# Will this change to a Trainium2 kernel pass its check?

The kernel runs 3 model parts in a row (unet, mamba780, pythia1b) on the 8 cores of one Trainium2 chip. It is written with Tile and Bass and kept as a source tree under src/, which a build step joins into one file. The check builds it, runs it in the instruction-level simulator with the race detector on, and compares the outputs with a reference. The source before the change passes.

## The change

~~~diff
--- a/src/common/consts.py
+++ b/src/common/consts.py
@@ -30,6 +30,7 @@
     g.affine_select(out=by_group, in_=by_group, compare_op=OP.not_equal, fill=1.0, base=0, pattern=[[0, 4], [-1, 4], [0, 8]], channel_multiplier=1)
     g.memset(s.identf[:], 0.0)
     diagonal(nc, s.identf[:], 128, 1.0)
+    g.memset(s.ones[:], 1.0)
     g.memset(s.mhalf[:], -0.5)
     g.memset(s.epsc[:, 0:1], 0.0)
     g.memset(s.epsc[:, 1:2], 1e-6)
@@ -49,7 +50,6 @@
 def third(k):
     nc, s = k.nc, k.s
     g = nc.gpsimd
-    g.memset(s.ones[:], 1.0)
     g.memset(s.onesf[:], 1.0)
     g.memset(s.negmask[:], 0.0)
     g.affine_select(out=s.negmask[:], in_=s.negmask[:], compare_op=OP.is_ge, fill=NEG, base=0, pattern=[[1, 128]], channel_multiplier=-1)
--- a/src/common/exchange.py
+++ b/src/common/exchange.py
@@ -1,6 +1,6 @@
 from contextlib import contextmanager
 from src.common.types import GROUP
-LOCAL = 2
+LOCAL = 3
 @contextmanager
 def opened(k, outs, pieces):
     with k.tc.collective(replica_groups=GROUP, shared_outs=outs, sems=pieces + LOCAL) as cc:
--- a/src/common/stream.py
+++ b/src/common/stream.py
@@ -6,11 +6,17 @@
         for dst, src in parts:
             k.nc.sync.dma_start(out=dst, in_=src).then_inc(k.ring[slot], 16)
         done[(k.ring[slot], 16 * len(parts))] = [tensor[:]]
-def now(k, name, loads, queue=None):
-    done, q = {}, queue or k.nc.sync
+def now(k, name, loads):
+    done = {}
     with k.tc.tile_critical(name=name, done=done):
-        for slot, tensor, parts in loads:
+        issue(k, done, loads)
+def start(k, x, vectors, weights):
+    done = {}
+    with k.tc.tile_critical(name="first_loads", done=done):
+        issue(k, done, x)
+        for slot, tensor, parts in vectors:
             for dst, src in parts:
-                q.dma_start(out=dst, in_=src).then_inc(k.ring[slot], 16)
+                k.nc.scalar.dma_start(out=dst, in_=src).then_inc(k.ring[slot], 16)
             done[(k.ring[slot], 16 * len(parts))] = [tensor[:]]
+        issue(k, done, weights, [(k.ring[slot], 16 * len(parts))])
 
--- /dev/null
+++ b/src/common/warm.py
@@ -0,0 +1,5 @@
+def warm(k, n, bank):
+    for _ in range(n):
+        m = k.nc.tensor.matmul(k.bank(bank), lhsT=k.s.ident[:], rhs=k.s.ones[:, 0:1].broadcast_to([128, 512]), start=True, stop=True)
+    m.then_inc(k.pe, 1)
+
--- a/src/loads.py
+++ b/src/loads.py
@@ -10,9 +10,10 @@
 def by_chunk(w, src):
     return [(w[:], src.rearrange("(c p) n -> p c n", p=128))]
 def start(k):
+    return [(0, k.s.xt, [(k.s.xt[:], k.i["unet_x"][:, :].rearrange("(a p) c -> p a c", p=128))])]
+def first(k):
     s, i = k.s, k.i
-    return [(0, s.xt, [(s.xt[:], i["unet_x"][:, :].rearrange("(a p) c -> p a c", p=128))]),
-            (1, s.wc1, taps(s.wc1, i["unet_w_c1"])),
+    return [(1, s.wc1, taps(s.wc1, i["unet_w_c1"])),
             (2, s.kn, [(s.kn[:], i["pythia1b_k_past"][:, 0].rearrange("b s e -> s b e"))])]
 def conv0(k):
     s, i = k.s, k.i
@@ -26,21 +27,18 @@
             (6, s.wo0, [(s.wo0[:], by_head[0])]), (7, s.wo1, [(s.wo1[:], by_head[1])])]
 def qkv(k):
     s, i = k.s, k.i
-    return [(8, s.wdt, repeated(s.wdt, i["mamba780_w_dt"][:, :])), (9, s.wu, repeated(s.wu, k.own(i["mamba780_w_u"][:, :], 384)))]
+    return [(8, s.wdt, repeated(s.wdt, i["mamba780_w_dt"][:, :])), (9, s.wu, repeated(s.wu, k.own(i["mamba780_w_u"][:, :], 384))),
+            (10, s.wbc, repeated(s.wbc, i["mamba780_w_u"][:, 3072:3328]))]
 def scores(k):
     s, i = k.s, k.i
-    return [(10, s.wbc, repeated(s.wbc, i["mamba780_w_u"][:, 3072:3328])), (11, s.wz, repeated(s.wz, i["mamba780_w_z"][:, :]))]
-def proj(k):
-    s, i = k.s, k.i
-    return [(0, s.wmo, by_chunk(s.wmo, i["mamba780_w_o"][:, :]))]
+    return [(11, s.wz, repeated(s.wz, i["mamba780_w_z"][:, :])), (3, s.pk, by_chunk(s.pk, i["pythia1b_w_k"][:, :])),
+            (4, s.pv, by_chunk(s.pv, i["pythia1b_w_v"][:, :])), (0, s.wmo, by_chunk(s.wmo, i["mamba780_w_o"][:, :]))]
 def project(k):
     s, i = k.s, k.i
-    return [(1, s.pup, by_chunk(s.pup, i["pythia1b_w_up"][:, :])), (3, s.pk, by_chunk(s.pk, i["pythia1b_w_k"][:, :]))]
+    return [(1, s.pup, by_chunk(s.pup, i["pythia1b_w_up"][:, :])), (2, s.po, by_chunk(s.po, i["pythia1b_w_o"][:, :]))]
 def tail(k):
     s, i = k.s, k.i
-    return [(4, s.pv, by_chunk(s.pv, i["pythia1b_w_v"][:, :])), (5, s.val, [(s.val[:], i["pythia1b_v_past"][:, 0].rearrange("b s e -> s b e"))])]
+    return [(5, s.val, [(s.val[:], i["pythia1b_v_past"][:, 0].rearrange("b s e -> s b e"))])]
 def down(k, first, last):
     return [(6 + n, k.s.pdown, [(k.s.pdown[:, 2 * n : 2 * n + 2, :], k.i["pythia1b_w_down"][256 * n : 256 * n + 256, :].rearrange("(c p) n -> p c n", p=128))]) for n in range(first, last)]
-def norm(k):
-    return [*down(k, 1, 4), (0, k.s.po, by_chunk(k.s.po, k.i["pythia1b_w_o"][:, :]))]
 
--- a/src/mamba/intake.py
+++ b/src/mamba/intake.py
@@ -2,27 +2,37 @@
 from src.common.types import FN, OP
 from src.mamba.config import CHUNKS, CUT, D, EPS, ORDER, OUT, T, UH
 def chunk(s, c):
-    return getattr(s, f"xf{c % 5}")[:, c // 5, :] if c < 10 else s.xe[:, c - 10, :]
+    return getattr(s, f"xf{c % 5}")[:, c // 5, :]
+def prepare(k):
+    g, s = k.nc.gpsimd, k.s
+    g.memset(s.sel5[:], 0.0)
+    g.affine_select(out=s.sel5[:], in_=s.sel5[:], compare_op=OP.not_equal, fill=1.0, base=0, pattern=[[-1, 5], [1, 128]], channel_multiplier=-5)
+    g.memset(s.u[:, :, UH - 3 : UH], 0.0)
+    g.memset(s.ones96[:], 1.0)
 def local_moves(k):
     nc, s = k.nc, k.s
-    nc.gpsimd.memset(s.u[:, :, UH - 3 : UH], 0.0)
-    nc.gpsimd.memset(s.ones96[:], 1.0)
-    for c in ORDER[0:10]:
-        n = 26 if c < 6 else 25
-        nc.sync.dma_start(out=s.xe[c // 2 : 5 * (n - 1) + c // 2 + 1 : 5, c % 2, :], in_=chunk(s, c)[0:n])
     nc.sync.dma_start(out=k.y0d[:, 1280:1536], in_=k.y0d[:, 0:256])
     mine = bass.ds(k.pid * OUT, OUT)
     nc.sync.dma_start(out=s.xres24[:], in_=k.y0d[CUT:T, mine])
     nc.sync.dma_start(out=s.xres[:], in_=k.y0d[0:T, mine].rearrange("(a p) c -> p a c", p=128))
     nc.sync.dma_start(out=k.o[0][:, :], in_=k.y0d[:, 0:1280])
+def repeat(k):
+    for n in range(2):
+        for a in range(5):
+            m = k.nc.tensor.matmul(k.bank(n, 128, T), lhsT=k.s.sel5[:, a, :], rhs=chunk(k.s, 2 * a + n)[0:26], start=a == 0, stop=a == 4)
+        m.then_inc(k.pe, 1)
 def gains(k):
     for i, c in enumerate(ORDER):
-        k.nc.vector.tensor_scalar(k.s.xg[:, c, :], chunk(k.s, c), k.s.gamf[:, c : c + 1], None, OP.mult).then_inc(k.dve, 1)
+        if c >= 10:
+            k.nc.vector.wait_ge(k.pe, i)
+        k.nc.vector.tensor_scalar(k.s.xg[:, c, :], chunk(k.s, c) if c < 10 else k.bank(c - 10, 128, T), k.s.gamf[:, c : c + 1], None, OP.mult).then_inc(k.dve, 1)
 def squares(k):
     for i, c in enumerate(ORDER):
         if i >= 4:
             k.nc.scalar.wait_ge(k.pe, i - 3)
-        k.nc.scalar.activation(k.s.sq[:, i % 4, :], chunk(k.s, c), FN.Square).then_inc(k.act, 1)
+        if c >= 10:
+            k.nc.scalar.wait_ge(k.dve, i + 1)
+        k.nc.scalar.activation(k.s.sq[:, i % 4, :], chunk(k.s, c) if c < 10 else k.bank(c - 10, 128, T), FN.Square).then_inc(k.act, 1)
 def summed(k, i):
     k.nc.tensor.wait_ge(k.act, i + 1)
     for tt in range(3):
--- a/src/mamba/plan.py
+++ b/src/mamba/plan.py
@@ -9,7 +9,7 @@
     *[(f"xf{n}", "late", 2560 + 1536 * n, (128, 2, 384), BF) for n in range(5)],
     *[(f"mgall{n}", "late", 6144 * (n % 2), (128, 8, 384), BF) for n in range(3)],
     ("xg", "act", 0, (128, 12, 384), BF),
-    ("xe", "act", 9216, (128, 2, 384), BF),
+    ("sel5", "act", 9216, (26, 5, 128), BF),
     ("act5", "act", 10752, (128, 5, 384), BF),
     ("gate", "act", 14592, (128, 3, 384), BF),
     ("rbc", "act", 16896, (128, 384), F32),
--- a/src/mamba/project.py
+++ b/src/mamba/project.py
@@ -4,9 +4,9 @@
 from src.mamba.config import CHUNKS, CUT, ORDER, T, TAIL, UH
 BANK = (4, 5, 0, 1, 4)
 CONV = (2, 7, 6, 2, 7)
-READY = (11, 12, 16, 18, 21)
+READY = (13, 14, 18, 20, 23)
 SCALED = (15, 16, 17, 18, 26)
-DONE = (19, 20, 22, 23, 25)
+DONE = (21, 22, 24, 25, 27)
 CONV_FREE = (0, 0, 0, 15, 16)
 def taps(k):
     for t in range(5):
@@ -28,6 +28,8 @@
             m = t.matmul(k.bank(CONV[n], 128, T), lhsT=s.dtap[:, n, j, :], rhs=s.u[:, n, UH - 3 + j : UH - 3 + j + T], start=j == 0, stop=j == 3)
         m.then_inc(k.pe, 1)
     for i, c in enumerate(ORDER):
+        if i == 10:
+            intake.repeat(k)
         t.wait_ge(k.dve, i + 1)
         last = [tile(0, c, i), tile(1, c, i), t.matmul(k.bank(6, 96, T), lhsT=s.wdt96[:, c, :], rhs=s.xg[:, c, :], start=i == 0, stop=i == CHUNKS - 1)]
         if i == CHUNKS - 1:
@@ -36,6 +38,7 @@
         if i:
             intake.summed(k, i - 1)
     intake.summed(k, CHUNKS - 1)
+    t.wait_ge(k.act, 12)
     whole(2)
     intake.spread(k)
     whole(3)
@@ -55,14 +58,14 @@
         v.wait_ge(k.pe, READY[n])
         v.tensor_mul(s.u[:, n, UH : UH + T], k.bank(BANK[n], 128, T), s.rbc[:]).then_inc(k.dve, 1)
     intake.gains(k)
-    intake.root(k, pe=15, dve=12)
+    intake.root(k, pe=17, dve=12)
     v.wait_ge(k.act, 13)
     v.tensor_mul(s.rem[:], k.bank(6, 96, T), s.rbc[0:96]).then_inc(k.dve, 1)
     for n in range(4):
         scaled(n)
     steps.running_sum(k, act=14, dve=18)
     scaled(4)
-    v.wait_ge(k.pe, 24)
+    v.wait_ge(k.pe, 26)
     v.tensor_tensor(s.gate24[:], k.bank(5, 128, 3 * TAIL).rearrange("p (n t) -> p n t", n=3), s.rbc[:, CUT:T].unsqueeze(1).broadcast_to([128, 3, TAIL]), OP.mult).then_inc(k.dve, 1)
 def scalar_engine(k):
     s, a = k.s, k.nc.scalar
@@ -70,7 +73,7 @@
         a.wait_ge(k.pe, DONE[n])
         a.activation(s.act5[:, n, :], k.bank(CONV[n], 128, T), FN.Silu).then_inc(k.act, 1)
     intake.squares(k)
-    a.wait_ge(k.pe, 17)
+    a.wait_ge(k.pe, 19)
     a.copy(s.rbc[:], k.bank(3, 128, T)).then_inc(k.act, 1)
     steps.positive(k, dve=14)
     for n in range(4):
@@ -80,10 +83,10 @@
     silu(4)
 def project(k, loads):
     s = k.s
-    x = [getattr(s, f"xf{n}")[:] for n in range(5)] + [s.xe[:]]
-    done = {(k.pe, 25): [s.wu[:], s.wbc[:], s.wz[:], s.wdt96[:], s.dtap[:], s.ones[:], s.identf[:], s.u[:], s.sq[:], s.rt[:], s.xg[:], *k.whole(*range(8))],
-            (k.act, 20): [*x, s.act5[:], s.gate24[:], s.dtv[:], s.sq[:], s.rbc[:], s.dtc[:], *k.whole(2, 6, 7)],
-            (k.dve, 27): [*x, s.xg[:], s.gamf[:], s.u[:], s.rem[:], s.run[:], s.parts[:], s.hi[:], s.rt[:], s.rbc[:], s.gate24[:], s.ones96[:], s.dtc[:], *k.whole(0, 4, 5, 6, 7)],
+    x = [getattr(s, f"xf{n}")[:] for n in range(5)] + [s.sel5[:]]
+    done = {(k.pe, 27): [*x, s.wu[:], s.wbc[:], s.wz[:], s.wdt96[:], s.dtap[:], s.ones[:], s.identf[:], s.u[:], s.sq[:], s.rt[:], s.xg[:], *k.whole(*range(8))],
+            (k.act, 20): [*x[:5], s.act5[:], s.gate24[:], s.dtv[:], s.sq[:], s.rbc[:], s.dtc[:], *k.whole(0, 2, 6, 7)],
+            (k.dve, 27): [*x[:5], s.xg[:], s.gamf[:], s.u[:], s.rem[:], s.run[:], s.parts[:], s.hi[:], s.rt[:], s.rbc[:], s.gate24[:], s.ones96[:], s.dtc[:], *k.whole(0, 4, 5, 6, 7)],
             (k.pool, 1): [s.rt[:], s.mhalf[:]]}
     with k.tc.tile_critical(name="mamba_project", done=done):
         stream.issue(k, done, loads, [(k.dve, 10)])
--- a/src/schedule.py
+++ b/src/schedule.py
@@ -9,8 +9,7 @@
         mamba(k)
         pythia(k)
 def unet(k):
-    stream.now(k, "first_loads", loads.start(k))
-    stream.now(k, "unet_vectors", vectors.residues(k), k.nc.scalar)
+    stream.start(k, loads.start(k), vectors.residues(k), loads.first(k))
     consts.first(k)
     consts.second(k)
     k.read_index()
@@ -30,8 +29,9 @@
     u_at.attend(k, loads.scores(k))
     steps.prepare(k)
     vectors.turn_pythia(k)
+    m_in.prepare(k)
     cache.turn_keys(k, 8, 12, (4, 5))
-    proj.output(k, loads.proj(k))
+    proj.output(k)
 def mamba(k):
     m_in.local_moves(k)
     m_pr.project(k, loads.project(k))
@@ -43,7 +43,7 @@
     ssd.gate(k, 2)
     ssd.grams(k)
 def pythia(k):
-    p_in.norm(k, loads.norm(k))
+    p_in.norm(k, loads.down(k, 1, 4))
     for a in range(2):
         ssd.pair(k, a)
         m_out.send(k, a)
--- a/src/unet/conv.py
+++ b/src/unet/conv.py
@@ -2,6 +2,7 @@
 from src.common.groupnorm import constants, scale_and_bias
 from src.common.types import FN, OP
 from src.common.vectors import UNET
+from src.common.warm import warm
 from src.unet.config import BIAS, SCALE, T, TAPS
 from src.unet.intake import pieces, silu
 ORDER = (1, 0, 2)
@@ -40,8 +41,8 @@
     h, out = pieces(k, src), pieces(k, dst)
     with exchange.opened(k, [p[:] for p in out], 5) as cc:
         used = [*constants(s), *k.whole(0, 2, 7)]
-        done = {(k.pe, 9): [w[:], *(p[:] for p in h), s.qsel[:], s.vrow_u[:], s.rsel[:], s.pb[:], *([s.ident[:], s.x0a[:], s.x0q[:], s.x0b[:]] if which else [])],
-                (k.pool, 1): used}
+        done = {(k.pe, 9): [w[:], *(p[:] for p in h), s.qsel[:], s.vrow_u[:], s.rsel[:], s.pb[:], *([s.x0a[:], s.x0q[:], s.x0b[:]] if which else [])],
+                (k.pe, 10): [s.ident[:], s.ones[:], *k.whole(6)], (k.pool, 1): used}
         if which:
             done |= {(k.dve, 12): [s.hla[:], *used], (k.act, 4): [s.hlb[:], s.x1a[:], s.x1b[:], s.pb[:], *used]}
         else:
@@ -52,6 +53,7 @@
             a.wait_ge(k.pe, 5)
             a.copy(s.pb[:], k.bank(2)).then_inc(k.act, 1)
             scale_and_bias(k, (1, k.bank(1, 128, 128), 6), (0, k.bank(0), 8), vg, vb, pe=8, dve=0, pool=0)
+            warm(k, 14, 6)
             if which:
                 a.wait_ge(k.pe, 7)
                 a.copy(s.x1b[:], k.bank(3, 32)).then_inc(k.act, 1)
--- a/src/unet/intake.py
+++ b/src/unet/intake.py
@@ -2,6 +2,7 @@
 from src.common.groupnorm import constants, scale_and_bias
 from src.common.types import FN
 from src.common.vectors import UNET, turn_residues
+from src.common.warm import warm
 from src.unet.config import BIAS, SCALE, T
 def pieces(k, which):
     return [getattr(k.s, f"h{which}{n}") for n in range(5)]
@@ -17,7 +18,7 @@
     out = pieces(k, "a")
     with exchange.opened(k, [p[:] for p in out], 5) as cc:
         used = [*constants(s), *k.whole(0, 2, 7)]
-        done = {(k.pe, 5): [s.xt[:], s.ident[:], s.vrow_u[:]], (k.act, 3): [s.x0a[:], s.x0b[:], s.x0q[:]], (k.act, 4): [s.hla[:]], (k.act, 5): [s.hlb[:], *used], (k.dve, 12): [*used, *k.whole(6)], (k.pool, 1): used}
+        done = {(k.pe, 5): [s.xt[:], s.vrow_u[:]], (k.pe, 6): [s.ident[:], s.ones[:], *k.whole(6)], (k.act, 3): [s.x0a[:], s.x0b[:], s.x0q[:]], (k.act, 4): [s.hla[:]], (k.act, 5): [s.hlb[:], *used], (k.dve, 12): used, (k.pool, 1): used}
         with k.tc.tile_critical(name="unet_intake", done=done):
             for g in range(4):
                 m = t.matmul(k.bank(1, 128, 128)[32 * g : 32 * g + 32], lhsT=s.xt[:, g, 4:160:5], rhs=s.ident[:], start=True, stop=True)
@@ -34,6 +35,7 @@
                 nc.scalar.wait_ge(sem, count)
                 nc.scalar.copy(dst[:], src).then_inc(k.act, 1)
             scale_and_bias(k, (1, k.bank(1, 128, 128), 1), (0, k.bank(0), 2), UNET.index("g_r1"), UNET.index("b_r1"), pe=4, dve=0, pool=0, vectors=4)
+            warm(k, 18, 6)
             silu(k, (11, 12))
         exchange.gather(k, cc, exchange.channels(out, s.hla, s.hlb, T))
 
--- a/src/unet/plan.py
+++ b/src/unet/plan.py
@@ -31,9 +31,9 @@
     ("negm", "act", 39040, (128, 12), BF),
     ("rec", "act", 39072, (128, 12), F32),
     ("vaug", "act", 39168, (128, 4, 3, 66), BF),
-    ("y0a", "act", 33408, (128, 512), BF),
-    ("y0b", "act", 34432, (32, 512), BF),
-    ("y0tok", "act", 35456, (128, 4, 160), BF),
+    ("y0b", "w_unet", 12288, (32, 512), BF),
+    ("y0tok", "w_unet", 13312, (128, 4, 160), BF),
+    ("y0a", "w_unet", 14592, (128, 512), BF),
     ("pt0", "late", 2560, (128, 4, 512), BF),
     ("pt1", "late", 6656, (128, 4, 512), BF),
     ("mixtok0", "w_unet", 0, (128, 4, 64), BF),
--- a/src/unet/proj.py
+++ b/src/unet/proj.py
@@ -1,8 +1,8 @@
-from src.common import exchange, stream
+from src.common import exchange
 from src.common.types import OP
 from src.common.vectors import UNET
 from src.unet.config import T
-def output(k, loads):
+def output(k):
     nc, s = k.nc, k.s
     t, v, a = nc.tensor, nc.vector, nc.scalar
     steps = [(s.wos[:, i, :], s.mixs_all[:].rearrange("p r f -> p (r f)")[:, i * T : i * T + T]) for i in range(4)]
@@ -13,7 +13,6 @@
         done = {(k.pe, 2): [s.wos[:], s.wo0[:], s.wo1[:], s.mixs_all[:], s.mix0_all[:], s.mix1_all[:]], (k.pe, 5): [s.qsel[:], s.pb[:], s.ident[:]],
                 (k.dve, 1): [s.y0a[:]], (k.dve, 2): [s.y0b[:], s.x1a[:], s.x1b[:], s.uvec[:], *k.whole(0, 2)], (k.act, 3): [s.y0tok[:], s.pb[:], *k.whole(2, 4, 5)]}
         with k.tc.tile_critical(name="unet_proj", done=done):
-            stream.issue(k, done, loads, [(k.pe, 1)])
             for lo, hi in ((0, 4), (4, 12), (12, 20)):
                 for n in range(lo, hi):
                     m = t.matmul(k.bank(2)[32 * (n % 4) : 32 * (n % 4) + 32], lhsT=steps[n][0][:, 4:160:5], rhs=steps[n][1], start=n < 4, stop=n >= 16)
~~~

## Review

The change moves tiles and loads, adds warm-up matmuls and shifts semaphore counts. In what order do the stages run, and which stages follow unet_proj and the moved load calls?

~~~text
$ cat -n src/schedule.py | sed -n '1,59p'
1	from src import loads
2	from src.common import consts, stream, vectors
3	from src.mamba import intake as m_in, output as m_out, project as m_pr, ssd, steps, tail as m_tail
4	from src.pythia import cache, heads, intake as p_in, output as p_out
5	from src.unet import attention as u_at, conv, intake as u_in, proj, qkv as u_qkv
6	def run(k):
7	    with k.tc.manual_schedule():
8	        unet(k)
9	        mamba(k)
10	        pythia(k)
11	def unet(k):
12	    stream.now(k, "first_loads", loads.start(k))
13	    stream.now(k, "unet_vectors", vectors.residues(k), k.nc.scalar)
14	    consts.first(k)
15	    consts.second(k)
16	    k.read_index()
17	    stream.now(k, "unet_biases", vectors.heads(k))
18	    u_in.intake(k)
19	    conv.first(k, loads.conv0(k))
20	    stream.now(k, "mamba_vectors", vectors.mamba(k))
21	    consts.third(k)
22	    vectors.turn_heads(k)
23	    cache.turn_keys(k, 0, 4, (4, 5))
24	    conv.second(k, loads.conv1(k))
25	    stream.now(k, "pythia_vectors", vectors.pythia(k))
26	    vectors.turn_mamba(k)
27	    m_pr.taps(k)
28	    cache.turn_keys(k, 4, 8, (4, 5))
29	    u_qkv.project(k, loads.qkv(k))
30	    u_at.attend(k, loads.scores(k))
31	    steps.prepare(k)
32	    vectors.turn_pythia(k)
33	    cache.turn_keys(k, 8, 12, (4, 5))
34	    proj.output(k, loads.proj(k))
35	def mamba(k):
36	    m_in.local_moves(k)
37	    m_pr.project(k, loads.project(k))
38	    m_tail.tail(k, loads.tail(k))
39	    ssd.gate(k, 0)
40	    m_out.tail(k, loads.down(k, 0, 1))
41	    p_in.receive(k)
42	    ssd.gate(k, 1)
43	    ssd.gate(k, 2)
44	    ssd.grams(k)
45	def pythia(k):
46	    p_in.norm(k, loads.norm(k))
47	    for a in range(2):
48	        ssd.pair(k, a)
49	        m_out.send(k, a)
50	    m_out.part(k, 0)
51	    ssd.pair(k, 2)
52	    m_out.send(k, 2)
53	    heads.heads(k)
54	    p_in.residual(k)
55	    p_out.down(k)
56	    m_out.part(k, 1)
57	    m_out.part(k, 2)
58	    p_out.finish(k)
59	    m_out.finish(k)
~~~

The order is known from src/schedule.py: unet, mamba, pythia. Which unet tiles lie in w_unet, act and late at the offsets where y0a, y0b and y0tok are now placed?

~~~text
$ cat -n src/unet/plan.py | sed -n '1,45p'
1	from src.common.types import BF, F32
2	TENSORS = [
3	    ("wc1", "w_unet", 0, (128, 3, 10, 160), BF),
4	    ("wc2", "w_unet", 9600, (128, 3, 10, 160), BF),
5	    ("wqkv", "w_unet", 19200, (128, 10, 576), BF),
6	    ("wo0", "w_unet", 30720, (64, 8, 160), BF),
7	    ("wo1", "late", 0, (64, 8, 160), BF),
8	    ("wos", "w_unet", 33280, (64, 4, 160), BF),
9	    *[(f"ha{n}", "act", 2048 * n, (128, 2, 512), BF) for n in range(5)],
10	    *[(f"hb{n}", "act", 10240 + 2048 * n, (128, 2, 512), BF) for n in range(5)],
11	    ("mix0_all", "w_unet", 4096, (64, 8, 512), BF),
12	    ("mix1_all", "act", 10240, (64, 8, 512), BF),
13	    ("mixs_all", "act", 18432, (64, 8, 256), BF),
14	    ("x1a", "act", 22528, (128, 512), F32),
15	    ("x1b", "act", 24576, (32, 512), F32),
16	    ("x0a", "act", 26624, (128, 512), BF),
17	    ("x0b", "act", 27648, (32, 512), BF),
18	    ("x0q", "act", 28672, (128, 128), BF),
19	    ("hla", "act", 28928, (128, 512), BF),
20	    ("hlb", "act", 29952, (32, 512), BF),
21	    ("pb", "act", 30976, (128, 512), BF),
22	    ("qtmp", "act", 30976, (64, 256), F32),
23	    ("nrm", "act", 32000, (128, 32), F32),
24	    ("xt", "act", 32128, (128, 4, 160), BF),
25	    ("q0", "act", 33408, (65, 512), BF),
26	    ("q1", "act", 34432, (65, 512), BF),
27	    ("qs", "act", 35456, (65, 256), BF),
28	    ("k0", "act", 35968, (65, 512), BF),
29	    ("k1", "act", 36992, (65, 512), BF),
30	    ("ks", "act", 38016, (65, 512), BF),
31	    ("negm", "act", 39040, (128, 12), BF),
32	    ("rec", "act", 39072, (128, 12), F32),
33	    ("vaug", "act", 39168, (128, 4, 3, 66), BF),
34	    ("y0a", "act", 33408, (128, 512), BF),
35	    ("y0b", "act", 34432, (32, 512), BF),
36	    ("y0tok", "act", 35456, (128, 4, 160), BF),
37	    ("pt0", "late", 2560, (128, 4, 512), BF),
38	    ("pt1", "late", 6656, (128, 4, 512), BF),
39	    ("mixtok0", "w_unet", 0, (128, 4, 64), BF),
40	    ("mixtok1", "w_unet", 512, (128, 4, 64), BF),
41	    ("mixtoks", "w_unet", 1024, (128, 2, 64), BF),
42	    ("mix0", "w_unet", 1280, (64, 512), BF),
43	    ("mix1", "w_unet", 2304, (64, 512), BF),
44	    ("mixs", "w_unet", 3328, (64, 256), BF),
45	]
~~~

mix0_all ends at 4096 plus 8192 in w_unet, and wc2 spans 9600 to 19200, over the new y0 offsets 12288 to 15616. Which mamba tiles lie in w_unet, act or late there and around sel5?

~~~text
$ cat -n src/mamba/plan.py | sed -n '1,52p'
1	from src.common.types import BF, F32
2	TENSORS = [
3	    ("wz", "w_mamba", 0, (128, 12, 384), BF),
4	    ("wmo", "w_mamba", 9216, (128, 24, 192), BF),
5	    ("wu", "w_mamba", 18432, (128, 12, 384), BF),
6	    ("wbc", "w_mamba", 27648, (128, 12, 256), BF),
7	    ("wdt", "w_mamba", 33792, (128, 12, 6), BF),
8	    ("wdt96", "w_mamba", 33952, (128, 12, 96), BF),
9	    *[(f"xf{n}", "late", 2560 + 1536 * n, (128, 2, 384), BF) for n in range(5)],
10	    *[(f"mgall{n}", "late", 6144 * (n % 2), (128, 8, 384), BF) for n in range(3)],
11	    ("xg", "act", 0, (128, 12, 384), BF),
12	    ("xe", "act", 9216, (128, 2, 384), BF),
13	    ("act5", "act", 10752, (128, 5, 384), BF),
14	    ("gate", "act", 14592, (128, 3, 384), BF),
15	    ("rbc", "act", 16896, (128, 384), F32),
16	    ("parts", "act", 18432, (96, 384), BF),
17	    ("vdt", "act", 19200, (128, 3, 384), BF),
18	    ("gt", "act", 21504, (128, 768), BF),
19	    ("mloc", "act", 23040, (128, 3, 384), BF),
20	    ("xres", "act", 25344, (128, 3, 192), BF),
21	    ("y1", "act", 26496, (128, 3, 192), BF),
22	    ("u", "act", 27648, (128, 5, 400), BF),
23	    ("sq", "act", 31648, (128, 4, 384), BF),
24	    ("dtv", "act", 34720, (96, 384), F32),
25	    ("run", "act", 36256, (96, 384), F32),
26	    ("rem", "act", 37792, (96, 384), F32),
27	    ("hi", "act", 39328, (96, 384), BF),
28	    ("rt", "act", 40096, (128, 8), F32),
29	    ("dtt", "act", 40128, (128, 3, 6), F32),
30	    ("pexp", "act", 40224, (96, 6, 24), BF),
31	    ("gate24", "act", 40512, (128, 3, 24), F32),
32	    ("xres24", "late", 10240, (24, 192), BF),
33	    ("ones96", "late", 10624, (96, 384), F32),
34	    ("g24", "act", 27648, (128, 3, 24), BF),
35	    ("ex24", "act", 27808, (128, 3, 6, 24), BF),
36	    ("m24", "act", 28672, (128, 3, 6, 24), BF),
37	    ("w24", "act", 29536, (128, 3, 24), F32),
38	    ("q24", "act", 29824, (128, 3, 24), BF),
39	    ("mg24", "act", 29984, (128, 3, 24), BF),
40	    ("ss24", "act", 30144, (1, 24), F32),
41	    ("mg24all", "act", 30240, (128, 8, 72), BF),
42	    ("ss24all", "act", 31392, (8, 24), F32),
43	    ("y1t", "act", 31488, (24, 192), BF),
44	    ("r24", "act", 31872, (24, 2), F32),
45	    ("dx", "act", 27648, (128, 2, 768), BF),
46	    ("mm", "act", 30720, (128, 2, 768), BF),
47	    ("wtmp", "act", 33792, (128, 384), F32),
48	    ("msq", "act", 35328, (128, 384), BF),
49	    ("ssrow", "act", 36096, (128, 3), F32),
50	    ("ssall", "act", 36128, (128, 8, 3), F32),
51	    ("r2", "act", 36224, (128, 6), F32),
52	]
~~~

A hazard is now named: sel5 at act 9216 plus 5*128*2 bytes ends at 10496 over mix1_all from 10240. In unet_proj, which instruction reads mix1_all?

~~~text
$ cat -n src/unet/proj.py | sed -n '1,48p'
1	from src.common import exchange, stream
2	from src.common.types import OP
3	from src.common.vectors import UNET
4	from src.unet.config import T
5	def output(k, loads):
6	    nc, s = k.nc, k.s
7	    t, v, a = nc.tensor, nc.vector, nc.scalar
8	    steps = [(s.wos[:, i, :], s.mixs_all[:].rearrange("p r f -> p (r f)")[:, i * T : i * T + T]) for i in range(4)]
9	    steps += [(w[:, r, :], mix[:, r, :]) for w, mix in ((s.wo0, s.mix0_all), (s.wo1, s.mix1_all)) for r in range(8)]
10	    xf = [getattr(s, f"xf{n}") for n in range(5)]
11	    rows = k.y0d[:, 0:1280].rearrange("(a p) c -> p a c", p=128)
12	    with exchange.opened(k, [*(p[:] for p in xf), rows], 6) as cc:
13	        done = {(k.pe, 2): [s.wos[:], s.wo0[:], s.wo1[:], s.mixs_all[:], s.mix0_all[:], s.mix1_all[:]], (k.pe, 5): [s.qsel[:], s.pb[:], s.ident[:]],
14	                (k.dve, 1): [s.y0a[:]], (k.dve, 2): [s.y0b[:], s.x1a[:], s.x1b[:], s.uvec[:], *k.whole(0, 2)], (k.act, 3): [s.y0tok[:], s.pb[:], *k.whole(2, 4, 5)]}
15	        with k.tc.tile_critical(name="unet_proj", done=done):
16	            stream.issue(k, done, loads, [(k.pe, 1)])
17	            for lo, hi in ((0, 4), (4, 12), (12, 20)):
18	                for n in range(lo, hi):
19	                    m = t.matmul(k.bank(2)[32 * (n % 4) : 32 * (n % 4) + 32], lhsT=steps[n][0][:, 4:160:5], rhs=steps[n][1], start=n < 4, stop=n >= 16)
20	                if hi == 20:
21	                    m.then_inc(k.pe, 1)
22	                for n in range(lo, hi):
23	                    for q in range(4):
24	                        m = t.matmul(k.bank(0)[32 * q : 32 * q + 32], lhsT=steps[n][0][:, q:160:5], rhs=steps[n][1], start=n == 0, stop=n == 19)
25	            m.then_inc(k.pe, 1)
26	            a.wait_ge(k.pe, 1)
27	            a.copy(s.pb[:], k.bank(2)).then_inc(k.act, 1)
28	            t.wait_ge(k.act, 1)
29	            t.matmul(k.bank(1, 32), lhsT=s.qsel[:], rhs=s.pb[:], start=True, stop=True).then_inc(k.pe, 1)
30	            for tile, (y, x1, ps) in enumerate(((s.y0a, s.x1a, k.bank(0)), (s.y0b, s.x1b, k.bank(1, 32)))):
31	                v.wait_ge(k.pe, 2 + tile)
32	                v.scalar_tensor_tensor(y[:], ps, s.uvec[0 : ps.shape[0], UNET.index("b_o"), tile : tile + 1], x1[:], OP.add, OP.add).then_inc(k.dve, 1)
33	            t.wait_ge(k.dve, 1)
34	            for g in range(4):
35	                m = t.matmul(k.bank(4, 128, 128, g * 128), lhsT=s.y0a[:, g * 128 : g * 128 + 128], rhs=s.ident[:], start=True, stop=True)
36	            m.then_inc(k.pe, 1)
37	            t.wait_ge(k.dve, 2)
38	            for g in range(4):
39	                m = t.matmul(k.bank(5, 128, 32, 32 * g), lhsT=s.y0b[:, g * 128 : g * 128 + 128], rhs=s.ident[0:32, 0:32], start=True, stop=True)
40	            m.then_inc(k.pe, 1)
41	            tok = s.y0tok[:].rearrange("p g (m r) -> p g r m", r=5)
42	            a.wait_ge(k.pe, 4)
43	            for g in range(4):
44	                m = a.copy(tok[:, g, 0:4, :], k.bank(4, 128, 128, g * 128).rearrange("p (r m) -> p r m", r=4))
45	            m.then_inc(k.act, 1)
46	            a.wait_ge(k.pe, 5)
47	            a.copy(tok[:, :, 4, :], k.bank(5, 128, 128).rearrange("p (g m) -> p g m", g=4)).then_inc(k.act, 1)
48	        exchange.gather(k, cc, [*exchange.channels(xf, s.y0a, s.y0b, 384), (rows, s.y0tok[:], "R p a c -> S p a (R c)", None)])
~~~

unet_proj line 9 builds the steps from mix1_all and line 19 multiplies mix[:, r, :] for r 0 to 7. Do lines 81 to 101 of attention.py, with attend, fill mix1_all before prepare?

~~~text
$ cat -n src/unet/attention.py | sed -n '81,101p'
81	        v.wait_ge(k.pe, PV[h])
82	        v.reciprocal(rec, o[:, :, 64]).then_inc(k.dve, 1)
83	        v.wait_ge(k.dve, NORM[h] - 1)
84	        v.tensor_tensor(hd.tok[h][:], o[:, :, 0:64], rec.unsqueeze(2).broadcast_to([128, n, 64]), OP.mult).then_inc(k.dve, 1)
85	    def copy(h):
86	        v.wait_ge(k.pe, BACK[h])
87	        v.tensor_scalar(hd.mix[h][:], k.bank(BANKP[h], 64), head(s, "bv_own")[64 * h : 64 * h + 64], None, OP.add).then_inc(k.dve, 1)
88	    maxima("s", 0, 1), maxima(0, 0, 1, 2, 3), maxima(1, 0, 1), norm("s"), maxima(1, 2, 3), norm(0), copy(0), norm(1), copy(1)
89	def attend(k, loads):
90	    s = k.s
91	    hd = Heads(s)
92	    with exchange.opened(k, [s.mixs_all[:], s.mix0_all[:], s.mix1_all[:]], 3) as cc:
93	        every = [*(x[:] for x in (*hd.q.values(), *hd.k.values(), *hd.tok.values(), s.pt0, s.pt1, s.negm, s.vaug, s.ident, s.rec, s.vu))]
94	        done = {(k.pe, 16): [*(p[:] for p in pieces(k, "a")), s.wqkv[:]], (k.pe, 33): every, (k.act, 13): [s.mixs[:]], (k.act, 18): every,
95	                (k.dve, 15): [s.mix0[:]], (k.dve, 18): [s.mix1[:], *every, *k.whole(0, 2, 4, 5, 6, 7)]}
96	        with k.tc.tile_critical(name="unet_attention", done=done):
97	            stream.issue(k, done, loads, [(k.pe, 3)])
98	            tensor_engine(k, hd)
99	            scalar_engine(k, hd)
100	            vector_engine(k, hd)
101	        exchange.gather(k, cc, [(dst[:], src[:], "R p f -> S p R f", None) for dst, src in ((s.mixs_all, s.mixs), (s.mix0_all, s.mix0), (s.mix1_all, s.mix1))])
~~~

attention.py lines 92 and 101 show the gather in attend fills mix1_all, ahead of prepare. Do the pages in docs/ say how manual_schedule, tile_critical and raw tensors at overlapping offsets are ordered or refused?

~~~text
$ grep -rnE 'manual_schedule|overlap|tile_critical|alloc_sbuf_tensor_at|program order' docs
(library or docs, not printed)
~~~

The docs search pointed to docs/trainium-docs/programming-models/02-tile.md lines 118 to 184. What are the rules there for aliases, done lists, counts and manual_schedule?

~~~text
$ cat -n docs/trainium-docs/programming-models/02-tile.md | sed -n '118,190p'
(library or docs, not printed)
~~~

Next, in conv.py, which increments of k.pe come after the point where warm is added, and which bank do they use?

~~~text
$ cat -n src/unet/conv.py | sed -n '12,71p'
12	        m = k.nc.tensor.matmul(k.bank(2 * tile)[32 * q : 32 * q + 32, lo:hi], lhsT=w[:, j, 5 * c + r, 4 if tile else q : 160 : 5],
13	                               rhs=piece[:, c, lo + j - 1 : hi + j - 1], start=False, stop=6 * r + n >= (26 if tile else 29))
14	    return m
15	def tensor_engine(k, which, w, h):
16	    s, t = k.s, k.nc.tensor
17	    for q in range(4):
18	        t.matmul(k.bank(0)[32 * q : 32 * q + 32], lhsT=s.vrow_u[:, q:160:5], rhs=s.rsel[:, which : which + 1].broadcast_to([10, T]), start=True, stop=False)
19	        t.matmul(k.bank(2)[32 * q : 32 * q + 32], lhsT=s.vrow_u[:, 4:160:5], rhs=s.rsel[:, (2 if q else which) : (3 if q else which + 1)].broadcast_to([10, T]), start=True, stop=False)
20	    if which:
21	        t.matmul(k.bank(0), lhsT=s.ident[:], rhs=s.x0a[:], start=False, stop=False)
22	        t.matmul(k.bank(1, 128, 128), lhsT=s.ident[:], rhs=s.x0q[:], start=True, stop=False)
23	        t.matmul(k.bank(3, 32), lhsT=s.ident[0:32, 0:32], rhs=s.x0b[:], start=True, stop=False)
24	    for r, piece in enumerate(h):
25	        for n in range(6):
26	            m = step(k, w, piece, r, n, 1)
27	        m.then_inc(k.pe, 1)
28	        for n in range(6):
29	            if r == 4 and n == 4:
30	                t.wait_ge(k.act, 1)
31	                for g in range(4):
32	                    m = t.matmul(k.bank(1, 128, 128)[32 * g : 32 * g + 32], lhsT=s.qsel[:], rhs=s.pb[:, 128 * g : 128 * g + 128], start=not which, stop=True)
33	                m.then_inc(k.pe, 1)
34	                t.matmul(k.bank(3, 32), lhsT=s.qsel[:], rhs=s.pb[:], start=not which, stop=True).then_inc(k.pe, 1)
35	            m = step(k, w, piece, r, n, 0)
36	    m.then_inc(k.pe, 1)
37	def conv(k, which, w, src, dst, vg, vb, loads):
38	    nc, s, n = k.nc, k.s, k.s.nrm
39	    a = nc.scalar
40	    h, out = pieces(k, src), pieces(k, dst)
41	    with exchange.opened(k, [p[:] for p in out], 5) as cc:
42	        used = [*constants(s), *k.whole(0, 2, 7)]
43	        done = {(k.pe, 9): [w[:], *(p[:] for p in h), s.qsel[:], s.vrow_u[:], s.rsel[:], s.pb[:], *([s.ident[:], s.x0a[:], s.x0q[:], s.x0b[:]] if which else [])],
44	                (k.pool, 1): used}
45	        if which:
46	            done |= {(k.dve, 12): [s.hla[:], *used], (k.act, 4): [s.hlb[:], s.x1a[:], s.x1b[:], s.pb[:], *used]}
47	        else:
48	            done |= {(k.dve, 11): used, (k.act, 2): [s.hla[:]], (k.act, 3): [s.hlb[:], s.pb[:], *used]}
49	        with k.tc.tile_critical(name=f"unet_conv{which}", done=done):
50	            stream.issue(k, done, loads, [(k.pe, 4)])
51	            tensor_engine(k, which, w, h)
52	            a.wait_ge(k.pe, 5)
53	            a.copy(s.pb[:], k.bank(2)).then_inc(k.act, 1)
54	            scale_and_bias(k, (1, k.bank(1, 128, 128), 6), (0, k.bank(0), 8), vg, vb, pe=8, dve=0, pool=0)
55	            if which:
56	                a.wait_ge(k.pe, 7)
57	                a.copy(s.x1b[:], k.bank(3, 32)).then_inc(k.act, 1)
58	                a.wait_ge(k.dve, 4)
59	                a.copy(s.x1a[:], k.bank(0)).then_inc(k.act, 1)
60	                a.wait_ge(k.dve, 11)
61	                a.activation(s.hlb[:], k.bank(3, 32), FN.Identity, bias=n[0:32, BIAS + 1 : BIAS + 2], scale=n[0:32, SCALE + 1 : SCALE + 2]).then_inc(k.act, 1)
62	                nc.vector.wait_ge(k.act, 3)
63	                nc.vector.wait_ge(k.dve, 11)
64	                nc.vector.tensor_scalar(s.hla[:], k.bank(0), n[:, SCALE : SCALE + 1], n[:, BIAS : BIAS + 1], OP.mult, OP.add).then_inc(k.dve, 1)
65	            else:
66	                silu(k, (10, 11))
67	        exchange.gather(k, cc, exchange.channels(out, s.hla, s.hlb, T))
68	def first(k, loads):
69	    conv(k, 0, k.s.wc1, "a", "b", UNET.index("g_r2"), UNET.index("b_r2"), loads)
70	def second(k, loads):
71	    conv(k, 1, k.s.wc2, "b", "a", UNET.index("g_at"), UNET.index("b_at"), loads)
~~~

In the groupnorm helper, which engine counts and which banks lie before and after the warm matmuls, and does it use bank 6?

~~~text
$ cat -n src/common/groupnorm.py | sed -n '1,41p'
1	from src.common.types import OP
2	from src.unet.config import BIAS, GROUP, MG, MV, RSTD, SCALE, ST, VAR
3	def scale_and_bias(k, first, second, vg, vb, pe, dve, pool, vectors=0):
4	    nc, n, start = k.nc, k.s.nrm, dve
5	    v, t = nc.vector, nc.tensor
6	    for i, (tile, ap, ready) in enumerate((first, second)):
7	        st, mv = n[:, ST + 6 * tile : ST + 6 * tile + 6], n[:, MV + 3 * tile : MV + 3 * tile + 3]
8	        v.wait_ge(k.pe, ready)
9	        v.bn_stats(st, ap).then_inc(k.dve, 1)
10	        v.wait_ge(k.dve, dve + 3 * i + 1)
11	        v.bn_aggr(mv[:, 0:2], st).then_inc(k.dve, 1)
12	        v.wait_ge(k.dve, dve + 3 * i + 2)
13	        v.scalar_tensor_tensor(mv[:, 2:3], mv[:, 0:1], mv[:, 0:1], mv[:, 1:2], OP.mult, OP.add).then_inc(k.dve, 1)
14	    if vectors:
15	        v.wait_ge(k.pe, vectors)
16	        v.tensor_copy(k.s.uvec[:], k.bank(6, 128, 32).rearrange("p (n r) -> p r n", n=2)[:, 0:10, :]).then_inc(k.dve, 1)
17	        dve += 1
18	    parts = [(k.s.ga, n[:, MV : MV + 3 : 2]), (k.s.gb, n[:, MV + 3 : MV + 6 : 2])]
19	    t.matmul(k.bank(7, 128, 2), lhsT=k.s.identf[:], rhs=k.s.epsc[:], start=True, stop=False)
20	    for i, tile in enumerate((first[0], second[0])):
21	        t.wait_ge(k.dve, start + 3 * i + 3)
22	        m = t.matmul(k.bank(7, 128, 2), lhsT=parts[tile][0][:], rhs=parts[tile][1], start=False, stop=i == 1)
23	    m.then_inc(k.pe, 1)
24	    mean, square = n[:, GROUP : GROUP + 1], n[:, GROUP + 1 : GROUP + 2]
25	    g, b = k.s.uvec[:, vg, :], k.s.uvec[:, vb, :]
26	    v.wait_ge(k.pe, pe + 1)
27	    v.tensor_copy(n[:, GROUP : GROUP + 2], k.bank(7, 128, 2)).then_inc(k.dve, 1)
28	    v.wait_ge(k.dve, dve + 7)
29	    v.scalar_tensor_tensor(n[:, VAR : VAR + 1], mean, mean, square, OP.mult, OP.subtract, reverse1=True).then_inc(k.dve, 1)
30	    v.tensor_scalar(n[:, MG : MG + 2], g, mean, None, OP.mult).then_inc(k.dve, 1)
31	    nc.gpsimd.wait_ge(k.dve, dve + 8)
32	    nc.gpsimd.tensor_tensor(n[:, RSTD : RSTD + 1], n[:, VAR : VAR + 1], k.s.mhalf[:], OP.pow).then_inc(k.pool, 1)
33	    v.wait_ge(k.dve, dve + 9)
34	    v.wait_ge(k.pool, pool + 1)
35	    rstd = n[:, RSTD : RSTD + 1]
36	    v.tensor_scalar(n[:, SCALE : SCALE + 2], g, rstd, None, OP.mult)
37	    for tile in range(2):
38	        v.scalar_tensor_tensor(n[:, BIAS + tile : BIAS + tile + 1], n[:, MG + tile : MG + tile + 1], rstd, b[:, tile : tile + 1],
39	                               OP.mult, OP.subtract, reverse1=True).then_inc(k.dve, 1)
40	def constants(s):
41	    return [s.nrm[:], s.uvec[:], s.ga[:], s.gb[:], s.mhalf[:], s.identf[:], s.epsc[:]]
~~~

In unet/intake.py, which instruction used bank 6 under the old count of dve 12, and which pe counts precede warm?

~~~text
$ cat -n src/unet/intake.py | sed -n '1,38p'
1	from src.common import exchange
2	from src.common.groupnorm import constants, scale_and_bias
3	from src.common.types import FN
4	from src.common.vectors import UNET, turn_residues
5	from src.unet.config import BIAS, SCALE, T
6	def pieces(k, which):
7	    return [getattr(k.s, f"h{which}{n}") for n in range(5)]
8	def silu(k, dve):
9	    s, n = k.s, k.s.nrm
10	    for tile, (dst, src) in enumerate(((s.hla, k.bank(0)), (s.hlb, k.bank(3, 32)))):
11	        rows = slice(0, src.shape[0])
12	        k.nc.scalar.wait_ge(k.dve, dve[tile])
13	        k.nc.scalar.activation(dst[:], src, FN.Silu, bias=n[rows, BIAS + tile : BIAS + tile + 1], scale=n[rows, SCALE + tile : SCALE + tile + 1]).then_inc(k.act, 1)
14	def intake(k):
15	    nc, s = k.nc, k.s
16	    t = nc.tensor
17	    out = pieces(k, "a")
18	    with exchange.opened(k, [p[:] for p in out], 5) as cc:
19	        used = [*constants(s), *k.whole(0, 2, 7)]
20	        done = {(k.pe, 5): [s.xt[:], s.ident[:], s.vrow_u[:]], (k.act, 3): [s.x0a[:], s.x0b[:], s.x0q[:]], (k.act, 4): [s.hla[:]], (k.act, 5): [s.hlb[:], *used], (k.dve, 12): [*used, *k.whole(6)], (k.pool, 1): used}
21	        with k.tc.tile_critical(name="unet_intake", done=done):
22	            for g in range(4):
23	                m = t.matmul(k.bank(1, 128, 128)[32 * g : 32 * g + 32], lhsT=s.xt[:, g, 4:160:5], rhs=s.ident[:], start=True, stop=True)
24	            m.then_inc(k.pe, 1)
25	            for g in range(4):
26	                for r in range(4):
27	                    m = t.matmul(k.bank(0, 128, 128, 128 * g)[32 * r : 32 * r + 32], lhsT=s.xt[:, g, r:160:5], rhs=s.ident[:], start=True, stop=True)
28	            m.then_inc(k.pe, 1)
29	            for g in range(4):
30	                m = t.matmul(k.bank(3, 32, 128, 128 * g), lhsT=s.xt[:, g, 4:160:5], rhs=s.ident[:], start=True, stop=True)
31	            m.then_inc(k.pe, 1)
32	            turn_residues(k).then_inc(k.pe, 1)
33	            for dst, src, sem, count in ((s.x0q, k.bank(1, 128, 128), k.dve, 1), (s.x0a, k.bank(0), k.dve, 4), (s.x0b, k.bank(3, 32), k.pe, 3)):
34	                nc.scalar.wait_ge(sem, count)
35	                nc.scalar.copy(dst[:], src).then_inc(k.act, 1)
36	            scale_and_bias(k, (1, k.bank(1, 128, 128), 1), (0, k.bank(0), 2), UNET.index("g_r1"), UNET.index("b_r1"), pe=4, dve=0, pool=0, vectors=4)
37	            silu(k, (11, 12))
38	        exchange.gather(k, cc, exchange.channels(out, s.hla, s.hlb, T))
~~~

groupnorm.py line 16 reads bank 6 as DVE increment 7, while lines 20 to 21 let PE pass at 6. Does turn_residues fill bank 6 at pe 4, and which ring slots does residues take?

~~~text
$ cat -n src/common/vectors.py | sed -n '1,77p'
1	from src.common.types import BF, F32
2	TENSORS = [
3	    ("vrow_u", "const", 3712, (10, 160), BF),
4	    ("uvec", "const", 4032, (128, 10, 2), F32),
5	    ("vu", "const", 4384, (128, 6), F32),
6	    ("hsel", "const", 4416, (128, 2), F32),
7	    ("gam", "const", 4448, (128, 12), BF),
8	    ("gamf", "const", 4480, (128, 12), F32),
9	    ("skipv", "const", 4544, (128, 3), F32),
10	    ("dtc", "const", 4576, (96, 5), F32),
11	    ("vm", "const", 4608, (128, 23), F32),
12	    ("vp", "const", 4704, (128, 80), F32),
13	    ("vrow_t", "w_pythia", 36864, (4, 640), BF),
14	    ("vrow_p", "w_pythia", 38144, (80, 128), BF),
15	    ("vrow_g", "w_pythia", 38400, (3, 128), BF),
16	    ("vrow_h", "w_pythia", 38656, (6, 128), BF),
17	    ("dtsrc", "w_pythia", 38912, (3, 6), BF),
18	    ("dtrow", "w_pythia", 38944, (3, 96), BF),
19	    ("headsel", "w_pythia", 39168, (6, 3, 128), F32),
20	]
21	UNET = ("g_r1", "b_r1", "b_c1c", "time", "g_r2", "b_r2", "b_c2c", "g_at", "b_at", "b_o")
22	HEAD = dict(bq_own=0, bk_own=1, bv_own=2, bq_sh=3, bk_sh=4, bv_sh=5)
23	G_O = 20
24	COLS = dict(g_a=(0, 16), b_a=(16, 16), g_m=(32, 16), b_m=(48, 16), b_q=(64, 2), b_k=(66, 2), b_v=(68, 2), b_up=(70, 8), cos=(78, 1), sin=(79, 1))
25	def head(s, name):
26	    return s.vu[:, HEAD[name] : HEAD[name] + 1]
27	def residues(k):
28	    srcs = [k.i["unet_" + name] for name in UNET]
29	    return [(8, k.s.vrow_u, [(k.s.vrow_u[n : n + 1, :], src[:, :] if len(src.shape) == 2 else src[:].unsqueeze(0)) for n, src in enumerate(srcs)])]
30	def turn_residues(k):
31	    s = k.s
32	    for n in range(2):
33	        for q in range(4):
34	            m = k.nc.tensor.matmul(k.bank(6, 128, 10, 16 * n)[32 * q : 32 * q + 32], lhsT=s.vrow_u[:, 4 if n else q : 160 : 5], rhs=s.ident[0:10, 0:10], start=True, stop=True)
35	    return m
36	def heads(k):
37	    s = k.s
38	    srcs = [k.i["unet_b_" + n][:] for n in "qkv"]
39	    return [(9, s.hsel, [(s.hsel[:], k.halves[k.own_row(), :].broadcast_to([128, 2]))]),
40	            (10, s.vrow_h, [(s.vrow_h[n : n + 1, :], k.own(src, 128).unsqueeze(0)) for n, src in enumerate(srcs)]
41	             + [(s.vrow_h[n + 3 : n + 4, 0:64], k.shared(src).unsqueeze(0)) for n, src in enumerate(srcs)])]
42	def turn_heads(k):
43	    k.nc.tensor.matmul(k.bank(6, 128, 6), lhsT=k.s.vrow_h[:], rhs=k.s.ident[0:6, 0:6], start=True, stop=True)
44	    k.nc.vector.tensor_copy(k.s.vu[:], k.bank(6, 128, 6))
45	def mamba(k):
46	    s, i = k.s, k.i
47	    taps, g = i["mamba780_taps"][:, :], i["mamba780_g_a"]
48	    return [(11, s.vrow_t, [(s.vrow_t[:, 0:384], k.own(taps, 384)), (s.vrow_t[:, 384:640], taps[:, 3072:3328])]),
49	            (9, s.vrow_g, [(s.vrow_g[:], i["mamba780_g_o"][:].rearrange("(r c) -> r c", c=128))]),
50	            (10, s.dtsrc, [(s.dtsrc[n : n + 1, :], i["mamba780_" + name][:].unsqueeze(0)) for n, name in enumerate(("dt_bias", "a_log", "skip"))]),
51	            (8, s.gam, [(s.gam[:, 0:10], g[0:1280].rearrange("(p c) -> p c", c=10)), (s.gam[:, 10:12], g[1280:1536].rearrange("(p c) -> p c", c=2))])]
52	def turn_mamba(k):
53	    nc, s = k.nc, k.s
54	    t = nc.tensor
55	    for n in range(5):
56	        t.matmul(k.bank(6, 128, 4, 4 * n), lhsT=s.vrow_t[:, 128 * n : 128 * n + 128], rhs=s.ident[0:4, 0:4], start=True, stop=True)
57	    t.matmul(k.bank(6, 128, 3, G_O), lhsT=s.vrow_g[:], rhs=s.ident[0:3, 0:3], start=True, stop=True)
58	    nc.vector.tensor_copy(s.vm[:], k.bank(6, 128, 23))
59	    nc.vector.tensor_copy(s.gamf[:], s.gam[:])
60	    nc.vector.tensor_copy(s.dtrow[:].rearrange("r (a b) -> r a b", a=3)[:, :, 0:6], s.dtsrc[:].unsqueeze(1).broadcast_to([3, 3, 6]))
61	    t.matmul(k.bank(6, 96, 3, 32), lhsT=s.dtrow[:], rhs=s.ident[0:3, 0:3], start=True, stop=True)
62	    nc.vector.tensor_copy(s.dtc[:, 0:3], k.bank(6, 96, 3, 32))
63	    for a in range(3):
64	        t.matmul(k.bank(6, 128, 1, 40 + a), lhsT=s.headsel[:, a, :], rhs=s.dtc[0:6, 2:3], start=True, stop=True)
65	    nc.vector.tensor_copy(s.skipv[:], k.bank(6, 128, 3, 40))
66	def pythia(k):
67	    s, i = k.s, k.i
68	    rows = [(COLS[n], i["pythia1b_" + n]) for n in ("g_a", "b_a", "g_m", "b_m", "b_q", "b_k", "b_v", "b_up")]
69	    return [(11, s.vrow_p, [(s.vrow_p[r : r + n, :], src[:].rearrange("(r c) -> r c", c=128)) for (r, n), src in rows]
70	             + [(s.vrow_p[COLS[n][0] : COLS[n][0] + 1, 0:32], i["pythia1b_" + n][:, :]) for n in ("cos", "sin")])]
71	def turn_pythia(k):
72	    nc, s = k.nc, k.s
73	    c = COLS["cos"][0]
74	    nc.tensor.matmul(k.bank(6, 128, 80), lhsT=s.vrow_p[:], rhs=s.ident[0:80, 0:80], start=True, stop=True)
75	    nc.vector.tensor_copy(s.vp[:], k.bank(6, 128, 80))
76	    nc.vector.tensor_copy(s.vp[32:64, c : c + 2], s.vp[0:32, c : c + 2])
77	    nc.vector.memset(s.vp[64:128, c : c + 1], 1.0)
~~~

The vectors.py lines show turn_residues writing bank 6 (line 34) and residues taking ring slot 8 (line 29), apart from slots 0, 1 and 2. Line 16 of groupnorm.py still reads bank 6 while the new warm matmuls write it. Does the check report this as a data race before the sel5 overlap matters?

## Verdict

1. The change puts 18 warm matmuls on bank 6 after scale_and_bias in unet/intake.py, moves the y0 tiles, puts the new sel5 in place of xe, and shifts loads and counts.
2. In unet_intake, turn_residues writes bank 6 (vectors.py 34). DVE copies it to uvec at groupnorm.py 16. Before, no later instruction of the section wrote bank 6, and done listed it at dve 12.
3. DVE increments 1 to 6 come from lines 9, 11 and 13, run twice; line 16 is increment 7. PE waits for 0+3*1+3 = 6 (line 21), multiplies into bank 7, then starts warm. No PE wait asks for 7, and between the instructions of a section's body Tile puts in no wait of its own (02-tile.md 118). The write and the DVE read are unordered: this weighs most and likely fires first.
4. In both convs vectors is 0, so line 16 does not run; the new done entry lists bank 6 at pe 10, the count that the last warm matmul brings.
5. A second fault: sel5 covers act 9216 to 9216+5*128*2 = 10496, mix1_all starts at 10240. attend gathers mix1_all (attention.py 101), prepare then writes sel5, and proj.py 19 reads mix1_all. In that written order the read would meet sel5 bytes.
6. The moved loads and LOCAL = 3 stay open, weighed as smaller.

Forecast: data race.

## The check

~~~text
tile_stack_unet_mamba780_pythia1b.py: 33 modules, 1478 lines
E   concourse.bass_interp.WorkerRaceCondition: Worker process crashed during simulation: 1 (exit code 1), 2 (exit code 1), 3 (exit code 1), 4 (exit code 1), 5 (exit code 1), 6 (exit code 1), 7 (exit code 1), 8 (exit code 1)
E   Worker 1 raised bass_rust.PsumBankConflict: PSUM bank conflict (core 0): PE WRITE(bank6) and the earlier DVE READ(bank6) both use PSUM bank 6, partitions 0-31, and nothing orders them: the earlier instruction is DVE instruction #9 and engine PE is only synchronized with DVE instructions through #8. Two engines may not access one 2048-byte PSUM bank within the same 32-partition quadrant at the same time, reads included and whether or not their bytes overlap (here partitions 0-127 on DVE and 0-127 on PE): the bank is one single-ported RAM per partition and the hardware does not arbitrate. On trn2 the NEFF runs to completion and NRT reports TRAINIUM_NC_ERROR_TYPE_PSUM_COLLISION (NRT_EXEC_COMPLETED_WITH_ERR, code 1004), a colliding read can return corrupted data and a colliding Activation or DVE write is mostly dropped; measured for every pairing of a PE write, an Activation read or write and a DVE read or write in one block, clean across quadrants and across banks. Order the two with a semaphore wait, or put them on different banks. (neuron-cc's scheduler fences such pairs, in a pas
E   Prior Instruction I-422 : DVE TensorCopy wait:S[pe]>=4 out=[dt.float32@timed_kernel/uvec_111_set:[[20, 128], [1, 20]]] in=[dt.float32@bank6_set:[[512, 128], [1, 10], [16, 2]]]  update:S[dve]++1 layer=timed_kernel
E   Current Instruction I-440 :  PE Matmult out=[dt.float32@bank6_set:[[512, 128], [1, 512]]] in=[dt.bfloat16@timed_kernel/ones_96_set:[[128, 128], [0, 512]], dt.bfloat16@timed_kernel/ident_94_set:[[128, 128], [1, 128]]] start_tensor_calc=True stop_tensor_calc=True tile_size=(128, 128) tile_position=(0, 0)  layer=timed_kernel
E   Prior READ AP: PhysicalAccessPattern(ap=[[512, 128], [1, 10], [16, 2]], offset=0, dtype=dt.float32, dynamic_ap_info=None, memref='bank6', memsetref='bank6_set', shape_register=None, bass_ap=None)
E   Current WRITE AP: PhysicalAccessPattern(ap=[[512, 128], [1, 512]], offset=0, dtype=dt.float32, dynamic_ap_info=None, memref='bank6', memsetref='bank6_set', shape_register=None, bass_ap=None)
E   Prior Instruction Traceback:
E     File "test_sim_stack_unet_mamba780_pythia1b.py", line 1161, in test_tile_stack_unet_mamba780_pythia1b
E       _rtest()
E     File "test_sim_stack_unet_mamba780_pythia1b.py", line 867, in test_tile_stack_unet_mamba780_pythia1b
E       _ret = tile_stack_unet_mamba780_pythia1b_kernel(tc, ins, outs)
E     File "src/main.py:27, in tile_stack_unet_mamba780_pythia1b_kernel
E       schedule__run(k)
E     File "src/schedule.py:8, in schedule__run
E       schedule__unet(k)
E     File "src/schedule.py:17, in schedule__unet
E       unet_intake__intake(k)
E     File "src/unet/intake.py:37, in unet_intake__intake
E       common_groupnorm__scale_and_bias(k, (1, k.bank(1, 128, 128), 1), (0, k.bank(0), 2), common_vectors__UNET.index("g_r1"), common_vectors__UNET.index("b_r1"), pe=4, dve=0, pool=0, vectors=4)
E     File "src/common/groupnorm.py:16, in common_groupnorm__scale_and_bias
E       v.tensor_copy(k.s.uvec[:], k.bank(6, 128, 32).rearrange("p (n r) -> p r n", n=2)[:, 0:10, :]).then_inc(k.dve, 1)
E   Current Instruction Traceback:
E     File "test_sim_stack_unet_mamba780_pythia1b.py", line 1161, in test_tile_stack_unet_mamba780_pythia1b
E       _rtest()
E     File "test_sim_stack_unet_mamba780_pythia1b.py", line 867, in test_tile_stack_unet_mamba780_pythia1b
E       _ret = tile_stack_unet_mamba780_pythia1b_kernel(tc, ins, outs)
E     File "src/main.py:27, in tile_stack_unet_mamba780_pythia1b_kernel
E       schedule__run(k)
E     File "src/schedule.py:8, in schedule__run
E       schedule__unet(k)
E     File "src/schedule.py:17, in schedule__unet
E       unet_intake__intake(k)
E     File "src/unet/intake.py:38, in unet_intake__intake
E       common_warm__warm(k, 18, 6)
E     File "src/common/warm.py:3, in common_warm__warm
E       m = k.nc.tensor.matmul(k.bank(bank), lhsT=k.s.ident[:], rhs=k.s.ones[:, 0:1].broadcast_to([128, 512]), start=True, stop=True)
E   (The other workers' errors are in this exception's `raised`, and on stderr.)
1 failed
~~~

## Finding the cause

The message answers yes: PsumBankConflict names DVE TensorCopy at groupnorm.py line 16 and the warm Matmult at warm.py line 3, PE being synchronized with DVE through instruction 8 while the copy is instruction 9. Does a wait of PE on DVE count 7 ahead of the 18 matmuls clear that conflict, and what does the run report then?

PsumBankConflict names the PE write of bank 6 by warm (warm.py line 3, called at unet/intake.py line 38) against the DVE read of bank 6 by the uvec copy (groupnorm.py line 16). In unet_intake, lines 9, 11 and 13 of groupnorm.py give DVE increments 1 to 6 over two tiles, and line 16 gives increment 7. PE waits at line 21 for 3 and then for 0+3*1+3 = 6, multiplies into bank 7 and runs straight into the warm matmuls, so the copy can still be reading. The message says PE is synchronized through DVE instruction 8 and the copy is 9. The added line warm(k, 18, 6) set it off, since it gave the bank a later writer inside the same section, which PE started after waiting only for 6.

~~~diff
--- a/src/unet/intake.py
+++ b/src/unet/intake.py
@@ -35,6 +35,7 @@
                 nc.scalar.wait_ge(sem, count)
                 nc.scalar.copy(dst[:], src).then_inc(k.act, 1)
             scale_and_bias(k, (1, k.bank(1, 128, 128), 1), (0, k.bank(0), 2), UNET.index("g_r1"), UNET.index("b_r1"), pe=4, dve=0, pool=0, vectors=4)
+            t.wait_ge(k.dve, 7)
             warm(k, 18, 6)
             silu(k, (11, 12))
         exchange.gather(k, cc, exchange.channels(out, s.hla, s.hlb, T))
~~~

The bank 6 conflict should be gone, because PE passes only after the uvec copy. The run then likely stops later, in unet_proj, on a read of mix1_all whose bytes from act 10240 to 10496, in 26 partitions, were last written through sel5.

~~~text
tile_stack_unet_mamba780_pythia1b.py: 33 modules, 1479 lines
E   concourse.bass_interp.WorkerFailure: Worker process crashed during simulation: 1 (exit code 1), 2 (exit code 1), 3 (exit code 1), 4 (exit code 1), 5 (exit code 1), 6 (exit code 1), 7 (exit code 1), 8 (exit code 1)
E   Worker 1 raised RuntimeError: Attempt to read data for sbuf tensor timed_kernel/mix1_all_144 (id: 58) accessed memory that's potentially conflicting with
E     - timed_kernel/sel5_192 (debug: Some(OpDebugInfo(OpDebugInfoData { op_name: None, tensorizer_id: None, filename: Some("tile_stack_unet_mamba780_pythia1b.py"), lineno: Some(1302), bass_funcname: Some("common_arena__place"), kernel_name: Some("test_tile_stack_unet_mamba780_pythia1b:timed_kernel"), 
E    [len(self.mem_ids) = 184]
E   caused by RuntimeError: in instruction I-1579: OpDebugInfo(OpDebugInfoData { op_name: None, tensorizer_id: None, filename: Some("tile_stack_unet_mamba780_pythia1b.py"), lineno: Some(1152), bass_funcname: Some("unet_proj__output"), kernel_name: Some("test_tile_stack_unet_mamba780_pythia1b:timed_kernel"), 
E   (The other workers' errors are in this exception's `raised`, and on stderr.)
1 failed
~~~

The bank 6 conflict no longer shows; the run now stops in unet_proj, where a read of mix1_all finds bytes last written through sel5. In w_unet, y0a ends at 14592+1024 = 15616 and wqkv starts at 19200. Does placing sel5 at w_unet 15616 clear the conflict, and does the check then pass?

The message names a read of mix1_all in unet_proj that meets bytes of sel5. The change put sel5 at act 9216; 5*128*2 = 1280 bytes end it at 10496, while mix1_all spans act from 10240. The added m_in.prepare(k) in schedule.py stands after attend, whose gather fills mix1_all (attention.py line 101), and before proj.output, which multiplies mix1_all (proj.py line 19). The memset and affine_select of sel5 thus replace 256 bytes of it in 26 partitions. The plan line of sel5 with the early prepare set it off. Of w_unet, wc2 (9600 to 19200) covers 15616 to 16896; it was last read in conv.second, and pdown loads follow m_pr.project.

~~~diff
--- a/src/mamba/plan.py
+++ b/src/mamba/plan.py
@@ -9,7 +9,7 @@
     *[(f"xf{n}", "late", 2560 + 1536 * n, (128, 2, 384), BF) for n in range(5)],
     *[(f"mgall{n}", "late", 6144 * (n % 2), (128, 8, 384), BF) for n in range(3)],
     ("xg", "act", 0, (128, 12, 384), BF),
-    ("sel5", "act", 9216, (26, 5, 128), BF),
+    ("sel5", "w_unet", 15616, (26, 5, 128), BF),
     ("act5", "act", 10752, (128, 5, 384), BF),
     ("gate", "act", 14592, (128, 3, 384), BF),
     ("rbc", "act", 16896, (128, 384), F32),
~~~

The read of mix1_all in unet_proj should no longer meet bytes of sel5. The check likely passes.

~~~text
tile_stack_unet_mamba780_pythia1b.py: 33 modules, 1479 lines
Relative error of output 0 in the simulator: 3.061e-03
Relative error of output 1 in the simulator: 4.607e-03
Relative error of output 2 in the simulator: 5.397e-03
1 passed
~~~

The fix was run again with one part left out at a time (lines of the changed kernel):
- src/mamba/plan.py:12: needed; without it: E   concourse.bass_interp.WorkerFailure: Worker process crashed during simulation: 1 (exit code 1), 2 (exit code 1), 3 (exit code 1), 4 (exit code 1), 6 (exit code 1), 7 (exit code 1), 8 (exit code 1)
- src/unet/intake.py:38: needed; without it: E   concourse.bass_interp.WorkerRaceCondition: Worker process crashed during simulation: 1 (exit code 1), 2 (exit code 1), 3 (exit code 1), 4 (exit code 1), 5 (exit code 1), 6 (exit code 1), 7 (exit c

## Why

The change failed on two faults in turn. First, warm(k, 18, 6) in unet/intake.py wrote PSUM bank 6 while nothing ordered it behind the DVE copy of that bank to uvec (groupnorm.py line 16). That copy is the seventh increment of k.dve in unet_intake, and PE had waited for 6 (line 21). The first run raised PsumBankConflict on this pair; with a PE wait for 7, the next run got past it. Second, sel5 at act 9216 to 10496 shared bytes with mix1_all, which starts at 10240. The new prepare call wrote sel5 between the gather in attend and the read in unet_proj, where that run stopped. With sel5 at w_unet 15616 the check passed; leaving out either edit failed again. Here, a new write over a value still to be read failed, and held once ordered behind that read or moved to other bytes.

Read before the verdict: src/schedule.py:1-59, src/unet/plan.py:1-45, src/mamba/plan.py:1-52, src/unet/proj.py:1-48, src/unet/attention.py:81-101, docs/trainium-docs/programming-models/02-tile.md:118-190, src/unet/conv.py:12-71, src/common/groupnorm.py:1-41, src/unet/intake.py:1-38, src/common/vectors.py:1-77.
